# Will this change to a Trainium2 kernel pass its check?

The kernel runs 3 model parts in a row (bitnet, griffin, tinyllama) on the 8 cores of one Trainium2 chip. It is written with Tile and Bass and kept as a source tree under src/, which a build step joins into one file. The check builds it, runs it in the instruction-level simulator with the race detector on, and compares the outputs with a reference. The source before the change passes.

## The change

~~~diff
--- a/src/bitnet/mlp.py
+++ b/src/bitnet/mlp.py
@@ -3,10 +3,13 @@
 from src.common.mm import ACT, Sums, chain
 from src.common.norms import rstd, spread
 from src.common.sums import added, scatter
-def load(k, j):
-    dst, w = k.arena[f"b_wgu{j}"], k.ins["bitnet_w_" + ("gate", "up")[j]]
-    main, rest = (dst[:, :16, :], in_runs(w[:REM0, :], 16)), (dst[:, 16:, :], in_blocks(w[REM0:, :]))
-    k.stream.load(main, rest, packet=2 * FFC)
+def load(k):
+    dst, moves = k.arena["b_wgu"], []
+    for j, name in enumerate(("gate", "up")):
+        w = k.ins["bitnet_w_" + name]
+        moves.append((dst[:, :16, j, :], in_runs(w[:REM0, :], 16)))
+        moves.append((dst[:, 16:, j, :], in_blocks(w[REM0:, :])))
+    k.stream.load(*moves, packet=2 * FFC)
 def load_down(k):
     a, w = k.arena, k.ins["bitnet_w_down"]
     k.nc.gpsimd.memset(a["b_wdr"][:], 0.0)
@@ -14,7 +17,7 @@
     k.stream.load((a["b_wdr"][16:64, :], w[384:FFC, :]))
 def pair_up(k):
     for j in range(2):
-        k.nc.gpsimd.tensor_copy(k.arena["b_wgur"][:, :, j, :], k.arena[f"b_wgu{j}"][:, :, FFC - 64 :])
+        k.nc.gpsimd.tensor_copy(k.arena["b_wgur"][:, :, j, :], k.arena["b_wgu"][:, :, j, FFC - 64 :])
     for c in range(2):
         k.nc.gpsimd.memset(k.arena[f"b_hidr{c}"][64:, :], 0.0)
 def scales(k, c, sums):
@@ -34,7 +37,7 @@
     nc.vector.tensor_mul(dst, act, relu)
 def gate_up(k, c, landed, sums):
     a, n, own = k.arena, CHUNKS[c][1], OWN[c]
-    w, wr = [a[f"b_wgu{j}"] for j in range(2)], a["b_wgur"][:].rearrange("p i j n -> p i (j n)")
+    w, wr = a["b_wgu"], a["b_wgur"][:].rearrange("p i j n -> p i (j n)")
     rest = landed[:, 16 * n :].rearrange("p (j b t) -> p j b t", j=4, b=2)
     rhs = chunks(landed, n) + [rest[:, j] for j in range(4)]
     order = [*ORDER, *range(16, KC)]
@@ -43,7 +46,7 @@
         if m == 3:
             return banks[m].feed(0, [(wr[:, i, :], rhs[i]) for i in part])
         for j in range(2):
-            last = banks[m].feed(j, [(w[j][:, i, m * 128 : (m + 1) * 128], rhs[i]) for i in part])
+            last = banks[m].feed(j, [(w[:, i, j, m * 128 : (m + 1) * 128], rhs[i]) for i in part])
         return last
     def first():
         for m in range(4):
--- a/src/bitnet/plan.py
+++ b/src/bitnet/plan.py
@@ -38,8 +38,7 @@
         Buf("b_xrrtok", (128, 2, 128), BF16, B_QKV, B_WO),
         Buf("b_xr", (128, 2, TOKENS), BF16, B_QKV, B_WO),
         Buf("b_xrr", (128, OWNS), BF16, B_QKV, B_WO),
-        Buf("b_wgu0", (128, KC, FFC), BF16, B_QKV, B_MLP),
-        Buf("b_wgu1", (128, KC, FFC), BF16, B_WO, B_MLP),
+        Buf("b_wgu", (128, KC, 2, FFC), BF16, B_QKV, B_MLP),
         Buf("b_wgur", (128, KC, 2, 64), BF16, B_WO, B_MLP),
         Buf("b_wd", (128, 3, D), BF16, B_MLP, B_DOWN),
         Buf("b_wdr", (128, D), BF16, B_MLP, B_DOWN),
--- a/src/bitnet/proj.py
+++ b/src/bitnet/proj.py
@@ -37,7 +37,7 @@
         return sums[j].feed(0, [(w[x], moving(c, landed, i)) for x, i in enumerate(heads)])
     for heads in ARRIVALS[:2]:
         for j in range(2):
-            k.marks.setdefault("b_proj", feed(j, heads))
+            feed(j, heads)
     for m in range(2):
         feed(m, ARRIVALS[2])
         nc.vector.tensor_add(x1[:, m, :], sums[m].ps[:], a["b_xr"][:, m, t0 : t0 + n])
--- a/src/schedule.py
+++ b/src/schedule.py
@@ -58,7 +58,7 @@
         b_inputs.scale(k)
         b_rot.tables(k)
     kv = b_qkv.kv(k, tables)
-    b_mlp.load(k, 0)
+    b_mlp.load(k)
     b_att.masks(k)
     k.rows.load_rows(k)
     b_inputs.load_residual(k)
@@ -80,14 +80,11 @@
     keep_warm(k, 4)
     return mixes
 def bitnet_mlp(k, mixes):
+    b_mlp.pair_up(k)
     x1, y = [], {}
     for c in range(2):
         b_proj.project(k, c, mixes)
         x1.append(b_proj.hand_out(k, c))
-        if c == 0:
-            k.stream.hold(k.marks["b_proj"])
-            b_mlp.load(k, 1)
-    b_mlp.pair_up(k)
     g_gates.constants(k)
     keep_warm(k, 6)
     k.arena.enter(stages.B_MLP)
@@ -126,15 +123,17 @@
     k.arena.enter(stages.G_MLP)
     g_mlp.gate_up(k, *x1)
     k.stream.hold(k.marks["g_gate"])
-    for load in (g_mlp.load_down, t_cache.load_queries, t_cache.load_pair, t_cache.load_values):
+    for load in (g_mlp.load_down, t_cache.load_queries, t_cache.load_pair):
         load(k)
-    k.outputs.store(0)
-    t_cache.load_output(k)
     k.arena.enter(stages.G_DOWN)
     y = {c: g_mlp.down(k, c) for c in (1, 0)}
     t_cache.join(k)
     keep_warm(k, 8)
     g_mlp.finish(k, 1, y[1])
+    k.stream.hold(k.marks["added"])
+    t_cache.load_values(k)
+    k.outputs.store(0)
+    t_cache.load_output(k)
     out = t_qkv.hand_over(k)
     g_mlp.finish(k, 0, y[0])
     k.arena.enter(stages.T_QKV)
--- a/src/tinyllama/plan.py
+++ b/src/tinyllama/plan.py
@@ -8,9 +8,9 @@
         Buf("t_wkvs", (128, 2, KC * DH), BF16, G_MLP, T_QKV),
         Buf("t_wkv", (128, KC, 2 * DH), BF16, G_MLP, T_QKV),
         Buf("t_kc", (128, OWN, BLOCKS, DH), BF16, B_MLP, G_WO),
-        Buf("t_vc", (128, OWN, BLOCKS, DH), BF16, G_MLP, T_ATT),
+        Buf("t_vc", (128, OWN, BLOCKS, DH), BF16, G_DOWN, T_ATT),
         Buf("t_kT", (128, OWN * BLOCKS // 2, 128), BF16, G_WO, T_ATT),
-        Buf("t_wo", (128, KC, MAIN), BF16, G_MLP, T_WO),
+        Buf("t_wo", (128, KC, MAIN), BF16, G_DOWN, T_WO),
         Buf("t_rot", (128, 2, 128), BF16, B_DOWN, T_QKV),
         Buf("t_sgn", (128, 2), F32, B_DOWN, T_QKV),
         Buf("t_mask", (OWN, OWN, GROUPS), BF16, B_DOWN, T_ATT),
~~~

## Review

The change merges b_wgu0 and b_wgu1 into one tile b_wgu opened at B_QKV, moves pair_up ahead of the projection, and delays t_cache.load_values and load_output behind a hold on marks "added". What order does src/schedule.py give to loads and stage entries in lines 1 to 80?

~~~text
$ cat -n src/schedule.py | sed -n '1,80p'
1	from concourse import mybir
2	from src.bitnet import attention as b_att
3	from src.bitnet import inputs as b_inputs
4	from src.bitnet import mlp as b_mlp
5	from src.bitnet import output as b_out
6	from src.bitnet import plan as b_plan
7	from src.bitnet import proj as b_proj
8	from src.bitnet import qkv as b_qkv
9	from src.bitnet import rotary as b_rot
10	from src.bitnet.config import SHARED
11	from src.common import consts, landing, norms, stages
12	from src.common.cores import Cores
13	from src.common.exchange import Exchange
14	from src.common.mm import ACT, keep_warm, warm
15	from src.common.rows import Rows
16	from src.common.weave import weave
17	from src.griffin import gates as g_gates
18	from src.griffin import handover as g_hand
19	from src.griffin import inputs as g_in
20	from src.griffin import mlp as g_mlp
21	from src.griffin import output as g_out
22	from src.griffin import plan as g_plan
23	from src.griffin import proj as g_proj
24	from src.tinyllama import attention as t_att
25	from src.tinyllama import cache as t_cache
26	from src.tinyllama import output as t_out
27	from src.tinyllama import plan as t_plan
28	from src.tinyllama import qkv as t_qkv
29	from src.tinyllama import rotary as t_rot
30	ENGINE = mybir.EngineType
31	ORDERED = {ENGINE.PE, ENGINE.Activation, ENGINE.DVE, ENGINE.Pool, ENGINE.SP}
32	def buffers(rows):
33	    own = consts.buffers() + rows.buffers() + landing.buffers() + norms.buffers()
34	    return own + b_plan.buffers() + g_plan.buffers() + t_plan.buffers()
35	def vectors():
36	    rows = Rows()
37	    for add in (b_plan.rows, g_plan.rows, t_plan.rows):
38	        add(rows)
39	    return rows
40	def run(k):
41	    with k.tc.manual_schedule(engines=ORDERED):
42	        k.rows.load_rows(k, first=True)
43	        b_inputs.load(k)
44	        b_inputs.load_tables(k)
45	        k.cores = Cores(k.nc)
46	        b_qkv.load(k)
47	        b_proj.load(k)
48	        consts.make(k)
49	        with Exchange(k, k.landing.aps() + b_plan.landings(k) + k.outputs.aps()) as k.exchange:
50	            mixes = bitnet_attention(k)
51	            griffin_in = bitnet_mlp(k, mixes)
52	            tinyllama_in = griffin(k, *griffin_in)
53	            tinyllama(k, *tinyllama_in)
54	def bitnet_attention(k):
55	    k.rows.turn(k, first=True)
56	    b_inputs.turn(k)
57	    def tables():
58	        b_inputs.scale(k)
59	        b_rot.tables(k)
60	    kv = b_qkv.kv(k, tables)
61	    b_mlp.load(k, 0)
62	    b_att.masks(k)
63	    k.rows.load_rows(k)
64	    b_inputs.load_residual(k)
65	    q = {0: b_qkv.q(k, 0)}
66	    b_qkv.trade(k, kv)
67	    b_qkv.gather_own(k)
68	    b_qkv.gather_shared(k)
69	    b_rot.query_tables(k)
70	    q[1] = b_qkv.q(k, 1)
71	    b_qkv.turn_q(k, 0, q[0])
72	    q[SHARED] = b_qkv.q(k, SHARED)
73	    for head in (1, SHARED):
74	        b_qkv.turn_q(k, head, q[head])
75	    k.arena.enter(stages.B_ATT)
76	    mixes = b_att.attention(k)
77	    k.arena.enter(stages.B_WO)
78	    k.rows.turn(k)
79	    b_inputs.residual(k)
80	    keep_warm(k, 4)
~~~

Lines 41 to 80 show b_mlp.load with enter(B_ATT) and enter(B_WO) following. How are the later stages, holds and the t_cache loads ordered up to the end of the file?

~~~text
$ cat -n src/schedule.py | sed -n '80,159p'
80	    keep_warm(k, 4)
81	    return mixes
82	def bitnet_mlp(k, mixes):
83	    x1, y = [], {}
84	    for c in range(2):
85	        b_proj.project(k, c, mixes)
86	        x1.append(b_proj.hand_out(k, c))
87	        if c == 0:
88	            k.stream.hold(k.marks["b_proj"])
89	            b_mlp.load(k, 1)
90	    b_mlp.pair_up(k)
91	    g_gates.constants(k)
92	    keep_warm(k, 6)
93	    k.arena.enter(stages.B_MLP)
94	    weave(b_mlp.gate_up(k, 0, *x1[0]), (1, [lambda: load_griffin(k)]))
95	    y[0] = b_mlp.down(k, 0)
96	    weave(b_mlp.gate_up(k, 1, *x1[1]))
97	    k.arena.enter(stages.B_DOWN)
98	    keep_warm(k, 4)
99	    b_mlp.finish(k, 0, y[0])
100	    x = g_hand.hand_over(k)
101	    y[1] = b_mlp.down(k, 1)
102	    b_out.output(k, 0)
103	    t_rot.matrices(k)
104	    t_rot.mask(k)
105	    k.arena.enter(stages.G_IN)
106	    keep_warm(k, 4)
107	    return x, y[1]
108	def load_griffin(k):
109	    k.stream.hold(k.marks["b_gate"])
110	    for load in (b_mlp.load_down, g_in.load, g_gates.load, g_proj.load, t_cache.load_keys):
111	        load(k)
112	def griffin(k, x, bitnet_tail):
113	    u = g_in.branches(k, *x)
114	    g_mlp.load(k, 0)
115	    b_mlp.finish(k, 1, bitnet_tail)
116	    keep_warm(k, 14)
117	    k.arena.enter(stages.G_GATE)
118	    ts = g_gates.gates(k, u)
119	    k.stream.hold(k.marks["g_gates"])
120	    g_mlp.load(k, 1)
121	    b_out.output(k, 1)
122	    keep_warm(k, 20)
123	    k.arena.enter(stages.G_WO)
124	    x1 = g_proj.project(k, ts)
125	    t_cache.turn_keys(k, 0, 60)
126	    k.arena.enter(stages.G_MLP)
127	    g_mlp.gate_up(k, *x1)
128	    k.stream.hold(k.marks["g_gate"])
129	    for load in (g_mlp.load_down, t_cache.load_queries, t_cache.load_pair, t_cache.load_values):
130	        load(k)
131	    k.outputs.store(0)
132	    t_cache.load_output(k)
133	    k.arena.enter(stages.G_DOWN)
134	    y = {c: g_mlp.down(k, c) for c in (1, 0)}
135	    t_cache.join(k)
136	    keep_warm(k, 8)
137	    g_mlp.finish(k, 1, y[1])
138	    out = t_qkv.hand_over(k)
139	    g_mlp.finish(k, 0, y[0])
140	    k.arena.enter(stages.T_QKV)
141	    warm(k, ACT.Exp)
142	    for c in (1, 0):
143	        g_out.output(k, c)
144	    keep_warm(k, 6)
145	    return out
146	def tinyllama(k, x, sums):
147	    t_qkv.project(k, x, sums)
148	    t_qkv.turn(k)
149	    k.arena.enter(stages.T_ATT)
150	    banks, new = t_att.scores(k)
151	    t_att.maxima(k, banks, new)
152	    t_att.weights(k, banks, new)
153	    mixes = t_att.mix(k)
154	    k.outputs.store(1)
155	    keep_warm(k, 8)
156	    k.arena.enter(stages.T_WO)
157	    t_out.output(k, mixes)
~~~

Which files in src define the arena, the stream, holds and marks, and where is each mark written or read?

~~~text
$ grep -rnE 'marks|class |def hold|\.hold\(|stream\b.*=|b_wgu|def enter|arena *=' src
src/main.py:32:        k = SimpleNamespace(tc=tc, nc=tc.nc, ins=ins, outs=outs, rows=vectors(), X=mybir.AxisListType.X, marks={})
src/main.py:33:        k.arena = Arena(sbuf, psum, buffers(k.rows))
src/main.py:34:        k.rows.k, k.stream, k.landing, k.outputs, k.pipeline = k, Stream(k), Landing(k), Outputs(k, 2), Pipeline(k)
src/griffin/gates.py:27:        k.marks.setdefault("g_gates", last)
src/griffin/proj.py:14:        k.marks["g_proj"] = feed(m, ORDER[:HALF])
src/griffin/inputs.py:14:        k.marks[f"g_in{j}"] = banks[j, m].feed(0, [(own_columns(w[:, i, j, :], m), x[i]) for i in part])
src/griffin/inputs.py:20:            k.stream.hold(k.marks["g_in0"])
src/griffin/mlp.py:10:    k.stream.load((k.arena[f"g_wgu{j}"][:], in_runs(w, KC)), packet=SMALL_PACKET)
src/griffin/mlp.py:25:            k.marks["g_gate"] = last
src/schedule.py:88:            k.stream.hold(k.marks["b_proj"])
src/schedule.py:109:    k.stream.hold(k.marks["b_gate"])
src/schedule.py:119:    k.stream.hold(k.marks["g_gates"])
src/schedule.py:128:    k.stream.hold(k.marks["g_gate"])
src/common/sums.py:9:    k.marks["added"] = sums.feed(0, [(ident, landed[:, r * n : (r + 1) * n]) for r in range(8)])
src/common/mm.py:10:class Sums:
src/common/landing.py:11:class Landing:
src/common/cores.py:5:class Cores:
src/common/outputs.py:3:class Outputs:
src/common/arena.py:7:class Buf:
src/common/arena.py:41:class Arena:
src/common/arena.py:48:    def enter(self, stage):
src/common/stream.py:7:class Stream:
src/common/stream.py:11:    def hold(self, until):
src/common/rows.py:5:class Rows:
src/common/exchange.py:9:class Exchange:
src/common/pipeline.py:3:class Pipeline:
src/common/norms.py:48:class Rstd:
src/tinyllama/cache.py:8:    k.stream.load((a["t_kc"][:], blocks(k.ins["tinyllama_k_past"])), packet=640)
src/tinyllama/cache.py:23:    k.stream.load((a["t_vc"][:], blocks(k.ins["tinyllama_v_past"])), packet=640)
src/build.py:43:class Module:
src/build.py:112:            self.edit(n.lineno, line.index(n.name.encode(), line.index(b"class " if isinstance(n, ast.ClassDef) else b"def ", n.col_offset) + 4), n.name, self.prefix + n.name)
src/bitnet/proj.py:40:            k.marks.setdefault("b_proj", feed(j, heads))
src/bitnet/inputs.py:9:        k.stream.load((k.arena[f"b_xtok{t}"][:n, :], k.ins["bitnet_x"][t0 : t0 + n, :]), packet=D // 2)
src/bitnet/mlp.py:7:    dst, w = k.arena[f"b_wgu{j}"], k.ins["bitnet_w_" + ("gate", "up")[j]]
src/bitnet/mlp.py:9:    k.stream.load(main, rest, packet=2 * FFC)
src/bitnet/mlp.py:17:        k.nc.gpsimd.tensor_copy(k.arena["b_wgur"][:, :, j, :], k.arena[f"b_wgu{j}"][:, :, FFC - 64 :])
src/bitnet/mlp.py:37:    w, wr = [a[f"b_wgu{j}"] for j in range(2)], a["b_wgur"][:].rearrange("p i j n -> p i (j n)")
src/bitnet/mlp.py:52:            k.marks.setdefault("b_gate", last)
src/bitnet/plan.py:41:        Buf("b_wgu0", (128, KC, FFC), BF16, B_QKV, B_MLP),
src/bitnet/plan.py:42:        Buf("b_wgu1", (128, KC, FFC), BF16, B_WO, B_MLP),
(43 lines in all)
~~~

Lines 82 to 90 show pair_up after both projections, and marks "added" is written in src/common/sums.py line 9. How does the arena place and free a buffer, and what does enter do?

~~~text
$ cat -n src/common/arena.py | sed -n '1,75p'
1	from dataclasses import dataclass
2	from concourse import mybir
3	SBUF_BYTES = 203 * 1024
4	ALIGN = 32
5	SIZE = {mybir.dt.bfloat16: 2, mybir.dt.float32: 4, mybir.dt.int32: 4}
6	@dataclass(frozen=True)
7	class Buf:
8	    name: str
9	    shape: tuple
10	    dtype: object
11	    first: int
12	    last: int
13	    @property
14	    def bytes(self):
15	        n = SIZE[self.dtype]
16	        for s in self.shape[1:]:
17	            n *= s
18	        return -(-n // ALIGN) * ALIGN
19	ORDERS = (
20	    lambda b: (-b.bytes, b.first, b.name),
21	    lambda b: (-b.bytes * (b.last - b.first + 1), b.name),
22	    lambda b: (-min(b.last - b.first, 8), -b.bytes, b.name),
23	)
24	def place(bufs, limit=SBUF_BYTES):
25	    plans = [_place(bufs, order) for order in ORDERS]
26	    end, offsets = min(plans, key=lambda p: p[0])
27	    assert end <= limit, f"SBUF plan: ends at {end} bytes, limit {limit}"
28	    return offsets
29	def _place(bufs, order):
30	    done, offsets = [], {}
31	    for b in sorted(bufs, key=order):
32	        taken = sorted((o, o + c.bytes) for c, o in done if c.first <= b.last and b.first <= c.last)
33	        at = 0
34	        for lo, hi in taken:
35	            if at + b.bytes <= lo:
36	                break
37	            at = max(at, hi)
38	        done.append((b, at))
39	        offsets[b.name] = at
40	    return max(o + b.bytes for b, o in done), offsets
41	class Arena:
42	    def __init__(self, sbuf, psum, bufs):
43	        self.sbuf, self.psum = sbuf, psum
44	        self.bufs = {b.name: b for b in bufs}
45	        assert len(self.bufs) == len(bufs), "two buffers share a name"
46	        self.offsets = place(bufs)
47	        self.tiles, self.by_tensor, self.stage = {}, {}, 0
48	    def enter(self, stage):
49	        assert stage > self.stage
50	        self.stage = stage
51	    def __getitem__(self, name):
52	        b = self.bufs[name]
53	        assert b.first <= self.stage <= b.last, f"{name}: stages {b.first} to {b.last}, used in {self.stage}"
54	        if name not in self.tiles:
55	            tile = self.tiles[name] = self.sbuf.tile(list(b.shape), b.dtype, name=name, offset=self.offsets[name])
56	            self.by_tensor[tile[:].tensor.name] = tile
57	        return self.tiles[name]
58	    def tile_of(self, ap):
59	        return self.by_tensor[ap.tensor.name]
60	    def bank(self, tag, shape, dtype=mybir.dt.float32):
61	        return self.psum[tag].tile(list(shape), dtype, name=f"ps_{tag}", tag=tag)
~~~

What does hold in src/common/stream.py wait on, and on which engine and queue does load issue?

~~~text
$ cat -n src/common/stream.py | sed -n '1,60p'
1	from concourse import mybir
2	SYNC = mybir.DependencyInfo(mybir.DependencyClass.Sync, mybir.DependencyReason.DATA)
3	RING = 6
4	PACKET = 512
5	SMALL_PACKET = 256
6	STORE = 2048
7	class Stream:
8	    def __init__(self, k):
9	        self.k, self.gate, self.turn = k, None, 0
10	        self.ring = [k.tc.alloc_semaphore(f"load_{i}") for i in range(RING)]
11	    def hold(self, until):
12	        self.gate = until
13	    def load(self, *moves, packet=PACKET):
14	        moves = list(moves)
15	        tc, tiles = self.k.tc, {dst.tensor.name: dst for dst, _ in moves}
16	        assert len(tiles) == 1, tiles.keys()
17	        tile, sem = self.k.arena.tile_of(moves[0][0]), self.ring[self.turn % RING]
18	        self.turn += 1
19	        with tc.tile_critical(name=f"load_{self.turn}", done={(sem, 16 * len(moves)): [tile[:]]}):
20	            section = tc.active_crit_inst
21	            for dst, src in moves:
22	                self.k.nc.sync.dma_start(out=dst, in_=src, max_dma_last_dim=packet).then_inc(sem, 16)
23	        if self.gate is not None:
24	            tc.add_manual_dep(section, self.gate.ins.name, SYNC, reason="loads wait for an exchange")
25	            self.gate = None
26	    def small(self, *moves):
27	        for dst, src in moves:
28	            self.k.nc.gpsimd.dma_start(out=dst, in_=src)
29	    def store(self, out, src):
30	        self.k.nc.sync.dma_start(out=out, in_=src, max_dma_last_dim=STORE)
~~~

The tiles b_wgu0 and b_wgu1 sit in src/bitnet/plan.py lines 41 and 42. What other BitNet buffers are listed, with which sizes and stages?

~~~text
$ cat -n src/bitnet/plan.py | sed -n '1,80p'
1	from concourse import bass
2	from src.bitnet.config import CHUNKS, D, DH, FFC, KC, MAIN, MIX, OWN, OWNS, TOKENS
3	from src.common.arena import Buf
4	from src.common.cores import BF16, F32
5	from src.common.stages import B_ATT, B_DOWN, B_MLP, B_QKV, B_WO, G_GATE, G_IN, G_WO
6	def buffers():
7	    out = [
8	        Buf("b_xtok0", (128, D), BF16, B_QKV, B_QKV),
9	        Buf("b_xtok1", (128, D), BF16, B_QKV, B_QKV),
10	        Buf("b_xtok2", (64, D), BF16, B_QKV, B_QKV),
11	        Buf("b_junk", (128, D), BF16, B_QKV, B_QKV),
12	        Buf("b_wqs", (128, KC, DH), BF16, B_QKV, B_QKV),
13	        Buf("b_xT", (128, KC, TOKENS), BF16, B_QKV, B_QKV),
14	        Buf("b_xoT", (128, KC, OWNS), BF16, B_QKV, B_QKV),
15	        Buf("b_ss", (128, 3), F32, B_QKV, B_QKV),
16	        Buf("b_rb", (128, TOKENS), F32, B_QKV, B_QKV),
17	        Buf("b_cs", (128, 3, 4, 64), BF16, B_QKV, B_QKV),
18	        Buf("b_cosT", (128, 3, TOKENS), F32, B_QKV, B_QKV),
19	        Buf("b_sinT", (128, 3, TOKENS), F32, B_QKV, B_QKV),
20	        Buf("b_turn", (128, 2, 2, TOKENS), BF16, B_QKV, B_QKV),
21	        Buf("b_wkv0", (128, KC // 2, 2, DH), BF16, B_QKV, B_QKV),
22	        Buf("b_wkv1", (128, KC // 2, 2, DH), BF16, B_QKV, B_QKV),
23	        Buf("b_wq0", (128, KC // 2, 3 * DH), BF16, B_QKV, B_QKV),
24	        Buf("b_wq1", (128, KC // 2, 3 * DH), BF16, B_QKV, B_QKV),
25	        Buf("b_vT", (128, TOKENS), BF16, B_QKV, B_QKV),
26	        Buf("b_kT", (128, 2, TOKENS), BF16, B_QKV, B_WO),
27	        Buf("b_v", (128, 2, 3 * DH), BF16, B_QKV, B_WO),
28	        Buf("b_qT", (128, 2, TOKENS), BF16, B_QKV, B_ATT),
29	        Buf("b_qsT", (128, OWNS), BF16, B_QKV, B_ATT),
30	        Buf("b_mask", (128, 128 + TOKENS), BF16, B_QKV, B_ATT),
31	        Buf("b_p", (128, 4, TOKENS), BF16, B_ATT, B_ATT),
32	        Buf("b_pT", (128, 3, 3, 128), BF16, B_ATT, B_ATT),
33	        Buf("b_sm", (128, 3, 8), F32, B_ATT, B_ATT),
34	        Buf("b_mix", (128, MIX), BF16, B_ATT, B_MLP),
35	        Buf("b_wom", (128, KC, MAIN), BF16, B_QKV, B_WO),
36	        Buf("b_wor", (128, KC, 128), BF16, B_QKV, B_WO),
37	        Buf("b_xrtok", (128, 3, MAIN), BF16, B_QKV, B_WO),
38	        Buf("b_xrrtok", (128, 2, 128), BF16, B_QKV, B_WO),
39	        Buf("b_xr", (128, 2, TOKENS), BF16, B_QKV, B_WO),
40	        Buf("b_xrr", (128, OWNS), BF16, B_QKV, B_WO),
41	        Buf("b_wgu0", (128, KC, FFC), BF16, B_QKV, B_MLP),
42	        Buf("b_wgu1", (128, KC, FFC), BF16, B_WO, B_MLP),
43	        Buf("b_wgur", (128, KC, 2, 64), BF16, B_WO, B_MLP),
44	        Buf("b_wd", (128, 3, D), BF16, B_MLP, B_DOWN),
45	        Buf("b_wdr", (128, D), BF16, B_MLP, B_DOWN),
46	        Buf("b_gated", (128, 2, 2, CHUNKS[0][1]), F32, B_MLP, B_MLP),
47	    ]
48	    for c, (_, n) in enumerate(CHUNKS):
49	        own, c = OWN[c], str(c)
50	        out += [
51	            Buf("b_mixown" + c, (128, KC, own), BF16, B_WO, B_WO),
52	            Buf("b_x1" + c, (128, 2, n), F32, B_WO, G_IN),
53	            Buf("b_x1r" + c, (128, own), F32, B_WO, G_IN),
54	            Buf("b_sq" + c, (128, 2, n), BF16, B_WO, B_MLP),
55	            Buf("b_sqr" + c, (128, own), BF16, B_WO, B_MLP),
56	            Buf("b_xg0" + c, (128, n), BF16, B_WO, B_DOWN),
57	            Buf("b_xg1" + c, (128, n), BF16, B_WO, B_DOWN),
58	            Buf("b_xgr" + c, (128, own), BF16, B_WO, B_DOWN),
59	            Buf("b_st" + c, (1, n + own), F32, B_WO, B_DOWN),
60	            Buf("b_r3" + c, (128, n), F32, B_MLP, B_MLP),
61	            Buf("b_hid" + c, (128, 3, n), BF16, B_MLP, B_DOWN),
62	            Buf("b_hidr" + c, (128, n), BF16, B_WO, B_DOWN),
63	            Buf("b_part" + c, (128, 16 * n + 8 * own), BF16, B_MLP, G_GATE),
64	            Buf("b_y" + c, (128, 2, n), BF16, B_DOWN, G_WO),
65	            Buf("b_yr" + c, (128, own), BF16, B_DOWN, G_GATE),
66	            Buf("b_ytok" + c, (own, 2, MAIN), BF16, B_DOWN, G_WO),
67	            Buf("b_yrtok" + c, (own, 128), BF16, B_DOWN, G_WO),
68	        ]
69	    return out
70	def rows(r):
71	    r.add("b_ga", 128, KC, lambda k: k.ins["bitnet_g_a"].rearrange("(i q) -> i q", q=128))
72	    gm = lambda k, q: k.ins["bitnet_g_m"].rearrange("(i q) -> i q", q=q)
73	    r.add("b_gm", 256, 1, lambda k: gm(k, 256)[bass.ds(k.cores.rank, 1), :])
74	    r.add("b_gmr", 128, 1, lambda k: gm(k, 128)[bass.ds(k.cores.pair + 16, 1), :])
75	def landings(k):
76	    return [k.arena[n][:] for n in ("b_kT", "b_v")]
~~~

The changed t_vc and t_wo lie in src/tinyllama/plan.py. What other TinyLlama buffers are listed, with which sizes and stages?

~~~text
$ cat -n src/tinyllama/plan.py | sed -n '1,60p'
1	from src.common.arena import Buf
2	from src.common.cores import BF16, F32
3	from src.common.stages import B_DOWN, B_MLP, G_DOWN, G_MLP, G_WO, T_ATT, T_QKV, T_WO
4	from src.tinyllama.config import BLOCKS, COLS, DH, GROUPS, KC, MAIN, OWN, SEQS
5	def buffers():
6	    return [
7	        Buf("t_wq", (128, KC, GROUPS * DH), BF16, G_MLP, T_QKV),
8	        Buf("t_wkvs", (128, 2, KC * DH), BF16, G_MLP, T_QKV),
9	        Buf("t_wkv", (128, KC, 2 * DH), BF16, G_MLP, T_QKV),
10	        Buf("t_kc", (128, OWN, BLOCKS, DH), BF16, B_MLP, G_WO),
11	        Buf("t_vc", (128, OWN, BLOCKS, DH), BF16, G_MLP, T_ATT),
12	        Buf("t_kT", (128, OWN * BLOCKS // 2, 128), BF16, G_WO, T_ATT),
13	        Buf("t_wo", (128, KC, MAIN), BF16, G_MLP, T_WO),
14	        Buf("t_rot", (128, 2, 128), BF16, B_DOWN, T_QKV),
15	        Buf("t_sgn", (128, 2), F32, B_DOWN, T_QKV),
16	        Buf("t_mask", (OWN, OWN, GROUPS), BF16, B_DOWN, T_ATT),
17	        Buf("t_xg0", (128, SEQS), BF16, G_DOWN, T_WO),
18	        Buf("t_xg1", (128, SEQS), BF16, G_DOWN, T_WO),
19	        Buf("t_sq", (128, 2, SEQS), BF16, G_DOWN, T_QKV),
20	        Buf("t_st", (1, SEQS), F32, G_DOWN, T_WO),
21	        Buf("t_rs", (128, SEQS), F32, T_QKV, T_QKV),
22	        Buf("t_qraw", (128, 4, SEQS), BF16, T_QKV, T_QKV),
23	        Buf("t_kvraw", (128, SEQS), BF16, T_QKV, T_QKV),
24	        Buf("t_q", (128, OWN, GROUPS), BF16, T_QKV, T_ATT),
25	        Buf("t_knew", (DH, OWN), BF16, T_QKV, T_ATT),
26	        Buf("t_vnew", (OWN, 2 * DH), BF16, B_DOWN, T_ATT),
27	        Buf("t_mx", (128, 4, OWN // 2, GROUPS), F32, T_ATT, T_ATT),
28	        Buf("t_mxb", (128, OWN, GROUPS), BF16, T_ATT, T_ATT),
29	        Buf("t_mxc", (COLS // 2, 2), F32, T_ATT, T_ATT),
30	        Buf("t_diag", (COLS // 2, 2, COLS // 2), BF16, T_ATT, T_ATT),
31	        Buf("t_top", (128, OWN, GROUPS), F32, T_ATT, T_ATT),
32	        Buf("t_d", (128, 2, OWN * BLOCKS // 2, GROUPS), F32, T_ATT, T_ATT),
33	        Buf("t_p", (128, 2, OWN * BLOCKS // 2, GROUPS), BF16, T_ATT, T_ATT),
34	        Buf("t_dnew", (OWN, OWN, GROUPS), F32, T_ATT, T_ATT),
35	        Buf("t_pnew", (OWN, OWN, GROUPS), BF16, T_ATT, T_ATT),
36	        Buf("t_rec", (DH, OWN, GROUPS), F32, T_ATT, T_ATT),
37	        Buf("t_odd", (DH, OWN, GROUPS), F32, T_ATT, T_ATT),
38	        Buf("t_mix", (128, GROUPS // 2, OWN), BF16, T_ATT, T_WO),
39	        Buf("t_y", (128, 2, SEQS), BF16, T_WO, T_WO),
40	        Buf("t_ytok", (SEQS, MAIN), BF16, T_WO, T_WO),
41	    ]
42	def rows(r):
43	    r.add("t_g_a", 256, 1, lambda k: k.ins["tinyllama_g_a"].rearrange("(o n) -> o n", o=1))
44	    for name in ("cos", "sin"):
45	        r.add("t_" + name, 128, 1, lambda k, name=name: k.ins["tinyllama_" + name][:, :], repeat=4)
~~~

The Griffin buffers share the arena with those of BitNet and TinyLlama. Which sizes and stages does src/griffin/plan.py give?

~~~text
$ cat -n src/griffin/plan.py | sed -n '1,70p'
1	from src.common.arena import Buf
2	from src.common.cores import BF16, F32
3	from src.common.stages import B_DOWN, B_MLP, B_WO, G_DOWN, G_GATE, G_IN, G_MLP, G_WO, T_ATT, T_QKV, T_WO
4	from src.griffin.config import CHUNKS, D, FFC, KC, MAIN, TAPS, TOKENS
5	VECTORS = ("g_a", "b_y", "b_u", "rate", "b_r", "b_i", "b_o", "g_m")
6	PAIR = (128, 2, TOKENS)
7	def buffers():
8	    out = [
9	        Buf("g_wyu", (128, KC, 2, MAIN), BF16, B_MLP, G_IN),
10	        Buf("g_wri", (128, KC, 2, MAIN), BF16, B_MLP, G_GATE),
11	        Buf("g_wo", (128, KC, MAIN), BF16, B_MLP, G_WO),
12	        Buf("g_wgu0", (128, KC, FFC), BF16, G_IN, G_MLP),
13	        Buf("g_wgu1", (128, KC, FFC), BF16, G_GATE, G_MLP),
14	        Buf("g_wd", (128, FFC // 128, D), BF16, G_GATE, G_DOWN),
15	        Buf("g_half", (128, 8), F32, B_WO, G_GATE),
16	        Buf("g_xg0", (128, TOKENS), BF16, B_DOWN, G_GATE),
17	        Buf("g_xg1", (128, TOKENS), BF16, B_DOWN, G_GATE),
18	        Buf("g_sq", PAIR, BF16, B_DOWN, G_MLP),
19	        Buf("g_st", (1, TOKENS), F32, B_DOWN, G_GATE),
20	        Buf("g_st2", (1, TOKENS), F32, G_WO, G_DOWN),
21	        Buf("g_rs", (128, TOKENS), F32, G_IN, G_IN),
22	        Buf("g_rs2", (128, TOKENS), F32, G_MLP, G_MLP),
23	        Buf("g_tmp", (128, 2, 2, TOKENS), F32, G_IN, G_IN),
24	        Buf("g_u", (128, 2, TAPS - 1 + TOKENS), F32, G_IN, G_IN),
25	        Buf("g_side", PAIR, BF16, G_IN, G_GATE),
26	        Buf("g_uc", PAIR, F32, G_IN, G_GATE),
27	        Buf("g_ub0", (128, TOKENS), BF16, G_IN, G_WO),
28	        Buf("g_ub1", (128, TOKENS), BF16, G_IN, G_WO),
29	        Buf("g_tr", PAIR, F32, G_GATE, G_GATE),
30	        Buf("g_ti", PAIR, F32, G_GATE, G_GATE),
31	        Buf("g_root", PAIR, F32, G_GATE, G_GATE),
32	        Buf("g_trail", PAIR, F32, G_GATE, G_GATE),
33	        Buf("g_ts0", (128, TOKENS), BF16, G_GATE, G_MLP),
34	        Buf("g_ts1", (128, TOKENS), BF16, G_GATE, G_MLP),
35	        Buf("g_x1", PAIR, F32, G_WO, G_DOWN),
36	        Buf("g_x1g0", (128, TOKENS), BF16, G_WO, G_DOWN),
37	        Buf("g_x1g1", (128, TOKENS), BF16, G_WO, G_DOWN),
38	        Buf("g_gated", (128, 2, 2, TOKENS), F32, G_MLP, G_MLP),
39	        Buf("g_hid", (128, FFC // 128, TOKENS), BF16, G_MLP, G_DOWN),
40	    ]
41	    for c, (_, n) in enumerate(CHUNKS):
42	        c = str(c)
43	        out += [
44	            Buf("g_part" + c, (128, 16 * n), BF16, G_DOWN, T_ATT),
45	            Buf("g_y" + c, (128, 2, n), BF16, G_DOWN, T_WO),
46	            Buf("g_ytok" + c, (n // 2, 2, MAIN), BF16, T_QKV, T_WO),
47	        ]
48	    return out
49	def rows(r):
50	    for name in VECTORS:
51	        r.add("g_" + name, 256, 1, lambda k, name=name: k.ins["griffin_" + name].rearrange("(o n) -> o n", o=1))
52	    r.add("g_taps", 256, TAPS, lambda k: k.ins["griffin_taps"][:, :])
~~~

The arena asserts stage range and a 203 * 1024 byte limit. The sizes and stage numbers decide the placement. Which values do src/griffin/config.py and src/common/stages.py give?

~~~text
$ grep -rnE '^[A-Z][A-Z0-9_, ]* *= ' src
src/main.py:11:ALL = ("core_a", "core_b", "hbm")
src/main.py:12:PAIR = ("core_a", "core_b")
src/main.py:13:BANKS = {"acc": 5, "tp": 2, "misc": 1}
src/griffin/config.py:1:D = 2048
src/griffin/config.py:2:KC = D // 128
src/griffin/config.py:3:MAIN = D // 8
src/griffin/config.py:4:TOKENS = 256
src/griffin/config.py:5:CHUNKS = ((0, 160), (160, 96))
src/griffin/config.py:6:FF = 4096
src/griffin/config.py:7:FFC = FF // 8
src/griffin/config.py:8:TAPS = 4
src/griffin/config.py:9:EPS = 1e-06
src/griffin/mlp.py:7:GROUPS = FFC // 128
src/griffin/plan.py:5:VECTORS = ("g_a", "b_y", "b_u", "rate", "b_r", "b_i", "b_o", "g_m")
src/griffin/plan.py:6:PAIR = (128, 2, TOKENS)
src/schedule.py:30:ENGINE = mybir.EngineType
src/schedule.py:31:ORDERED = {ENGINE.PE, ENGINE.Activation, ENGINE.DVE, ENGINE.Pool, ENGINE.SP}
src/common/mm.py:2:ACT = mybir.ActivationFunctionType
src/common/mm.py:3:ALU = mybir.AluOpType
src/common/mm.py:4:BANK = 512
src/common/stages.py:1:B_QKV, B_ATT, B_WO, B_MLP, B_DOWN, G_IN, G_GATE, G_WO, G_MLP, G_DOWN, T_QKV, T_ATT, T_WO = range(13)
src/common/landing.py:4:SLOT = 6400
src/common/landing.py:5:STATS = 384
src/common/landing.py:6:SLOTS = {"b_mix": 0, "b_x1": 1, "b_sum": 2, "g_x": 0, "g_u": 1, "g_ts": 2, "g_x1": 0, "g_sum": 1, "t_x": 2, "t_mix": 0, "t_y": 1}
src/common/landing.py:7:SUMS = {"b_x10": 0, "b_x11": 1, "g_x": 2, "g_x1": 0, "t_x": 2}
src/common/cores.py:2:CORES = 8
src/common/cores.py:3:PAIRS = 4
src/common/cores.py:4:GROUP = [list(range(CORES))]
src/common/cores.py:10:BF16 = mybir.dt.bfloat16
src/common/cores.py:11:F32 = mybir.dt.float32
src/common/arena.py:3:SBUF_BYTES = 203 * 1024
src/common/arena.py:4:ALIGN = 32
src/common/arena.py:5:SIZE = {mybir.dt.bfloat16: 2, mybir.dt.float32: 4, mybir.dt.int32: 4}
src/common/arena.py:19:ORDERS = (
src/common/stream.py:2:SYNC = mybir.DependencyInfo(mybir.DependencyClass.Sync, mybir.DependencyReason.DATA)
src/common/stream.py:3:RING = 6
src/common/stream.py:4:PACKET = 512
src/common/stream.py:5:SMALL_PACKET = 256
src/common/stream.py:6:STORE = 2048
src/common/consts.py:4:MASKED = -32768.0
(93 lines in all)
~~~

The sizes of src/griffin/config.py are known. Which values does the BitNet config file give?

~~~text
$ grep -rnE . src/bitnet/config.py
1:D = 2560
2:KC = D // 128
3:DH = 128
4:HPP = 5
5:SHARED = 2
6:GROUPS = 4
7:TOKENS = 320
8:CHUNKS = ((0, 256), (256, 64))
9:OWN = (128, 32)
10:OWNS = sum(OWN)
11:TILES = ((0, 128), (128, 128), (256, 64))
12:MIX = 2 * TOKENS + OWNS
13:MAIN = 256
14:REM0 = 2048
15:FF = 3456
16:FFC = FF // 8
17:SCALE = 0.088388348
18:EPS = 1e-06
19:TAIL = 16 * CHUNKS[0][1] + 8 * OWN[0]
~~~

The mark "added" comes from src/common/sums.py line 9. Does griffin's finish call added?

~~~text
$ cat -n src/griffin/mlp.py | sed -n '1,75p'
1	from src.common.layout import HALF, ORDER, chunks, in_runs
2	from src.common.mm import ACT, Sums
3	from src.common.norms import Rstd
4	from src.common.stream import SMALL_PACKET
5	from src.common.sums import added, scatter
6	from src.griffin.config import CHUNKS, D, EPS, FFC, KC, MAIN, TOKENS
7	GROUPS = FFC // 128
8	def load(k, j):
9	    w = k.ins["griffin_w_m" + ("gate", "up")[j]]
10	    k.stream.load((k.arena[f"g_wgu{j}"][:], in_runs(w, KC)), packet=SMALL_PACKET)
11	def load_down(k):
12	    dst, w = k.arena["g_wd"], k.ins["griffin_w_mdown"]
13	    k.stream.load(*((dst[:, m, :], w[m * 128 : (m + 1) * 128, :]) for m in range(GROUPS)))
14	def gate_up(k, landed, rows):
15	    nc, a = k.nc, k.arena
16	    w, x, rs = [a[f"g_wgu{j}"] for j in range(2)], chunks(landed, TOKENS), a["g_rs2"]
17	    banks = [Sums(k, 2, TOKENS) for _ in range(GROUPS)]
18	    def feed(m, part):
19	        for j in range(2):
20	            last = banks[m].feed(j, [(w[j][:, i, m * 128 : (m + 1) * 128], x[i]) for i in part])
21	        return last
22	    for m in range(GROUPS):
23	        last = feed(m, ORDER[:HALF])
24	        if m == 1:
25	            k.marks["g_gate"] = last
26	            scale = Rstd(k, rows, D, EPS)
27	    for m in range(GROUPS):
28	        feed(m, ORDER[HALF:])
29	        if m == 0:
30	            scale.spread(rs[:])
31	        gate, up = (a["g_gated"][:, m % 2, j, :] for j in range(2))
32	        nc.vector.tensor_mul(gate, banks[m][0], rs[:])
33	        nc.vector.tensor_mul(up, banks[m][1], rs[:])
34	        nc.scalar.activation(gate, gate, ACT.Gelu_apprx_tanh)
35	        nc.vector.tensor_mul(a["g_hid"][:, m, :], gate, up)
36	def down(k, c):
37	    a, (t0, n) = k.arena, CHUNKS[c]
38	    hid, w, part = a["g_hid"], a["g_wd"], a[f"g_part{c}"]
39	    landed = []
40	    for m in range(2):
41	        cols = lambda g: slice(g * MAIN + m, (g + 1) * MAIN, 2)
42	        src = part[:, m * 8 * n : (m + 1) * 8 * n]
43	        terms = lambda g: [(w[:, i, cols(g)], hid[:, i, t0 : t0 + n]) for i in range(GROUPS)]
44	        k.pipeline.run(src, 8, terms, [hid, w])
45	        landed.append(k.landing.data("g_sum", 8 * n, 16 * t0 + m * 8 * n))
46	        scatter(k, landed[m], src)
47	    return landed
48	def finish(k, c, landed):
49	    a, (t0, n) = k.arena, CHUNKS[c]
50	    for m in range(2):
51	        k.nc.vector.tensor_add(a[f"g_y{c}"][:, m, :], added(k, landed[m]), a["g_x1"][:, m, t0 : t0 + n])
~~~

The views in src/bitnet/mlp.py change. Do the new views and the order of pair_up's reads agree with the load and gate_up?

~~~text
$ cat -n src/bitnet/mlp.py | sed -n '1,75p'
1	from src.bitnet.config import CHUNKS, D, EPS, FFC, KC, MAIN, OWN, REM0, TAIL
2	from src.common.layout import HALF, ORDER, chunks, in_blocks, in_runs
3	from src.common.mm import ACT, Sums, chain
4	from src.common.norms import rstd, spread
5	from src.common.sums import added, scatter
6	def load(k, j):
7	    dst, w = k.arena[f"b_wgu{j}"], k.ins["bitnet_w_" + ("gate", "up")[j]]
8	    main, rest = (dst[:, :16, :], in_runs(w[:REM0, :], 16)), (dst[:, 16:, :], in_blocks(w[REM0:, :]))
9	    k.stream.load(main, rest, packet=2 * FFC)
10	def load_down(k):
11	    a, w = k.arena, k.ins["bitnet_w_down"]
12	    k.nc.gpsimd.memset(a["b_wdr"][:], 0.0)
13	    k.stream.load(*((a["b_wd"][:, m, :], w[m * 128 : (m + 1) * 128, :]) for m in range(3)))
14	    k.stream.load((a["b_wdr"][16:64, :], w[384:FFC, :]))
15	def pair_up(k):
16	    for j in range(2):
17	        k.nc.gpsimd.tensor_copy(k.arena["b_wgur"][:, :, j, :], k.arena[f"b_wgu{j}"][:, :, FFC - 64 :])
18	    for c in range(2):
19	        k.nc.gpsimd.memset(k.arena[f"b_hidr{c}"][64:, :], 0.0)
20	def scales(k, c, sums):
21	    n, own, a = CHUNKS[c][1], OWN[c], k.arena
22	    ps = a.bank("misc", (own, 4))
23	    for h in range(2):
24	        terms = [(sums[:, h * own : (h + 1) * own], a["c_ones8"][:]), (sums[:, n:], a["c_half"][:, h : h + 1])]
25	        chain(k.nc, ps[:, h : h + 1], terms)
26	    return rstd(k, ps[:, :2], D, EPS, cube=True)
27	def gated(k, dst, c, turn, gate, up):
28	    nc, a = k.nc, k.arena
29	    p, n = dst.shape
30	    relu, act = (a["b_gated"][:p, turn % 2, j, :n] for j in range(2))
31	    nc.scalar.activation(relu, gate, ACT.Relu)
32	    nc.vector.tensor_mul(act, relu, up)
33	    nc.vector.tensor_mul(relu, relu, a[f"b_r3{c}"][:p])
34	    nc.vector.tensor_mul(dst, act, relu)
35	def gate_up(k, c, landed, sums):
36	    a, n, own = k.arena, CHUNKS[c][1], OWN[c]
37	    w, wr = [a[f"b_wgu{j}"] for j in range(2)], a["b_wgur"][:].rearrange("p i j n -> p i (j n)")
38	    rest = landed[:, 16 * n :].rearrange("p (j b t) -> p j b t", j=4, b=2)
39	    rhs = chunks(landed, n) + [rest[:, j] for j in range(4)]
40	    order = [*ORDER, *range(16, KC)]
41	    banks = []
42	    def feed(m, part):
43	        if m == 3:
44	            return banks[m].feed(0, [(wr[:, i, :], rhs[i]) for i in part])
45	        for j in range(2):
46	            last = banks[m].feed(j, [(w[j][:, i, m * 128 : (m + 1) * 128], rhs[i]) for i in part])
47	        return last
48	    def first():
49	        for m in range(4):
50	            banks.append(Sums(k, 1 if m == 3 else 2, n))
51	            last = feed(m, order[:HALF])
52	            k.marks.setdefault("b_gate", last)
53	            if m == 1:
54	                r3 = scales(k, c, sums)
55	        feed(0, order[HALF:])
56	        spread(k, a[f"b_r3{c}"][:], r3, [(0, own), (own, own)])
57	    def group(m):
58	        if m:
59	            feed(m, order[HALF:])
60	        gated(k, a[f"b_hid{c}"][:, m, :], c, m, banks[m][0], banks[m][1])
61	    def last():
62	        feed(3, order[HALF:])
63	        up = a["b_gated"][64:128, 0, 1, :n]
64	        k.nc.scalar.copy(up, banks[3].ps[64:128, :])
65	        relu, act = a["b_gated"][:64, 0, 0, :n], a["b_gated"][:64, 1, 0, :n]
66	        k.nc.scalar.activation(relu, banks[3].ps[:64, :], ACT.Relu)
67	        k.nc.vector.tensor_mul(act, relu, up)
68	        k.nc.vector.tensor_mul(relu, relu, a[f"b_r3{c}"][:64])
69	        k.nc.vector.tensor_mul(a[f"b_hidr{c}"][:64], act, relu)
70	    return [first] + [lambda m=m: group(m) for m in range(3)] + [last]
71	def down(k, c):
72	    a, n, own = k.arena, CHUNKS[c][1], OWN[c]
73	    hid, hidr, w, wr, part = a[f"b_hid{c}"], a[f"b_hidr{c}"], a["b_wd"], a["b_wdr"], a[f"b_part{c}"]
74	    def terms(cols):
75	        return [(w[:, m, cols], hid[:, m, :]) for m in range(3)] + [(wr[:, cols], hidr[:])]
~~~

The views of load, pair_up and gate_up agree in shape. Does the check agree that the changed kernel passes?

## Verdict

1. The change alters placement (one b_wgu, t_vc and t_wo from G_DOWN), pair_up's place and the mark that holds the late loads.
2. Memory: b_wgu is 20 * 2 * 432 * 2 = 34560 bytes, from B_QKV. The old sum of the two tiles at B_MLP is the same. The first order of arena.py, worked for the large tiles, likely stays below 203 * 1024; the small tiles were not all placed. This is the risk that weighs most, and it likely comes out as fitting.
3. Shared bytes: place separates tiles whose stages overlap. Uses after the change lie within the declared stages: load at B_QKV, pair_up at B_WO, gate_up at B_MLP, t_vc and t_wo from G_DOWN.
4. Queues: pair_up on gpsimd now stands ahead of the projection, but the b_wgu load is ungated and issued earlier on sync. The mark "added" comes from finish(1), before the held load, whose sends were issued in down. Loads behind it are read in T_ATT and T_WO. No cycle is seen.
5. Values: load, pair_up and gate_up use the same index order i, j, n.

Forecast: passes.

## The check

~~~text
tile_stack_bitnet_griffin_tinyllama.py: 42 modules, 1797 lines
Relative error of output 0 in the simulator: 5.387e-03
Relative error of output 1 in the simulator: 6.932e-03
Relative error of output 2 in the simulator: 7.009e-03
1 passed
~~~

## What the pass rests on

The check passed, with relative errors of 5.387e-03, 6.932e-03 and 7.009e-03, which leaves open what the early pair_up rests on. This patch issues b_mlp.load after pair_up. Does the check then report a read of b_wgu before its bytes are written?

The change lets pair_up copy the last 64 columns of each half of b_wgu to b_wgur before the projection. Its safety rests on b_mlp.load standing earlier in program order, in bitnet_attention, since Tile makes the gpsimd copy wait for the load's semaphore count when the load is traced first. With the load traced after pair_up, the copy has no writer to wait for, the load waits for the copy instead, and gpsimd reads b_wgu while it is unwritten. The kernel should fail as a bad read, at the build or in the simulator.

~~~diff
--- a/src/schedule.py
+++ b/src/schedule.py
@@ -58,7 +58,6 @@
         b_inputs.scale(k)
         b_rot.tables(k)
     kv = b_qkv.kv(k, tables)
-    b_mlp.load(k)
     b_att.masks(k)
     k.rows.load_rows(k)
     b_inputs.load_residual(k)
@@ -81,6 +80,7 @@
     return mixes
 def bitnet_mlp(k, mixes):
     b_mlp.pair_up(k)
+    b_mlp.load(k)
     x1, y = [], {}
     for c in range(2):
         b_proj.project(k, c, mixes)
~~~

The bad read is likely the gpsimd tensor_copy in pair_up, src/bitnet/mlp.py, which should read b_wgu before any write. The message likely says uninitialized and names b_wgu; no deadlock and no race detector name is expected.

~~~text
tile_stack_bitnet_griffin_tinyllama.py: 42 modules, 1797 lines
E   concourse.bass_interp.WorkerFailure: Worker process crashed during simulation: 1 (exit code 1), 2 (exit code 1), 3 (exit code 1), 4 (exit code 1), 5 (exit code 1), 6 (exit code 1), 7 (exit code 1), 8 (exit code 1)
E   Worker 1 raised RuntimeError: Attempt to read data for sbuf tensor b_wgu_1078 (id: 59) accessed memory that's uninitialized [len(self.mem_ids) = 167]
E   caused by RuntimeError: in instruction I-1079: OpDebugInfo(OpDebugInfoData { op_name: None, tensorizer_id: None, filename: Some("tile_stack_bitnet_griffin_tinyllama.py"), lineno: Some(770), bass_funcname: Some("bitnet_mlp__pair_up"), kernel_name: Some("test_tile_stack_bitnet_griffin_tinyllama:timed_kernel"), 
E   (The other workers' errors are in this exception's `raised`, and on stderr.)
1 failed
~~~

## Why

In the changed src/schedule.py, bitnet_attention traces b_mlp.load, which fills b_wgu through Stream.load on sync and lists the tile under done= with its semaphore count. bitnet_mlp traces pair_up later, at its head; its gpsimd tensor_copy reads the last 64 columns of each half. This version passed. With the load moved directly after pair_up, the check failed: worker 1 raised a read of uninitialized memory in b_wgu, in bitnet_mlp__pair_up. That run bears out that the early copy rests on the load traced ahead of it. The runs do not isolate the new placement of the tiles, the shifted turns of the six load semaphores, or the hold on the mark "added".

In these runs, the kernel held where the loads of the gate and up weights were traced before the pair_up copy that reads them, and failed where the load was traced after it.

Read before the verdict: src/schedule.py:1-80, src/schedule.py:80-159, src/common/arena.py:1-75, src/common/stream.py:1-60, src/bitnet/plan.py:1-80, src/tinyllama/plan.py:1-60, src/griffin/plan.py:1-70, src/griffin/mlp.py:1-75, src/bitnet/mlp.py:1-75.
